# Will this change to a Trainium2 kernel pass its check?

The kernel runs 3 model parts in a row (loftr, wavlm, wan) on the 8 cores of one Trainium2 chip. It is written with Tile and Bass and kept as a source tree under src/, which a build step joins into one file. The check builds it, runs it in the instruction-level simulator with the race detector on, and compares the outputs with a reference. The source before the change passes.

## The change

~~~diff
--- a/src/common/lanes.py
+++ b/src/common/lanes.py
@@ -1,4 +1,5 @@
 from contextlib import contextmanager
+LN_EXP, GELU = "natural_log_exp_and_others", "gelu_apprx_tanh_and_others"
 class Lane:
     def __init__(self, tc, engine, name):
         self.e, self.sem, self.n, self.held = engine, tc.alloc_semaphore(name), 0, []
@@ -30,6 +31,8 @@
         if key not in self._me:
             self._me[key] = engine.partition_id()
         return self._me[key]
+    def table(self, name):
+        self.nc.scalar.preload_act_table_set(name)
     @contextmanager
     def section(self, name, extra=()):
         done = {}
--- a/src/loftr/front.py
+++ b/src/loftr/front.py
@@ -26,9 +26,9 @@
     s.small.up(nc.scalar.dma_start(out=t["l_bv"][0:1, :], in_=ins["loftr_b_v"].unsqueeze(0)), 16)
     s.small.holds(t["l_bias"], t["l_bv"], t["l_vrows"])
     s.rows.holds(t["l_vrows"])
-def later_loads(s, t, ins):
-    for name, src in (("wo", "w_o"), ("wup", "w_mup"), ("wdown", "w_mdown")):
-        s.halves(("l", name), t["l_" + name], ins["loftr_" + src])
+def later_loads(s, t, ins, names):
+    for name in names:
+        s.halves(("l", name), t["l_w" + name.lstrip("m")], ins["loftr_w_" + name])
 def tokens_in(h, s, k, t):
     nc, pe, dve = h.nc, h.pe, h.dve
     bank = h.bank[0]
--- a/src/loftr/layer.py
+++ b/src/loftr/layer.py
@@ -1,4 +1,5 @@
 from src.common import consts, vectors
+from src.common.lanes import GELU, LN_EXP
 from src.loftr import attend, close, front
 def _names(t, *names):
     return [t["l_" + n] for n in names]
@@ -8,6 +9,7 @@
         nc.gpsimd.memset(t["l_qbd"][:, :, :, :], 0.0)
         zeroed = h.pool.up(nc.gpsimd.memset(t["l_v1"][:, :, :], 1.0))
         front.loads(h, s, k, t, ins)
+        h.table(LN_EXP)
         h.dve.wait(*s.at["eye"])
         h.pe.wait(h.dve, consts.first(h, k))
         x = front.tokens_in(h, s, k, t)
@@ -40,6 +42,7 @@
         mixed = attend.mix(h, k, t, pa, pb)
         x1, x1b = close.project(h, k, t, mixed)
         have = close.second_norm(h, k, t, x1b)
+        h.table(GELU)
         y = close.feed_forward(h, k, t, have)
         h.pe.holds(*_names(t, "got", "sm", "v1", "qbd", "pa", "pb", "mix", "mixT", "x1b", "sq", "h", "hid", "wo", "wup", "wdown", "bias"), *h.bank)
         h.pe.holds(*(k[n] for n in ("ident", "ones", "pick80", "masked")))
--- a/src/schedule.py
+++ b/src/schedule.py
@@ -31,10 +31,11 @@
     y1_all = nc.dram_tensor("y1_all", [8, 64, 768], BF16)
     loftr.opening(h, s, k, l, ins)
     with s.block(h, "stream_loftr"):
-        loftr_front.later_loads(s, l, ins)
+        loftr_front.later_loads(s, l, ins, ("o", "mup"))
     wavlm.zeros(h, k, w)
     exchange.gather(tc, l["l_got"][:, :, :], l["l_send"][:, :])
-    with s.block(h, "stream_wavlm", small=s.late):
+    with s.block(h, "stream_wavlm", gate=l["l_got"], small=s.late):
+        loftr_front.later_loads(s, l, ins, ("mdown",))
         wavlm_loads.loads(s, w, ins)
         wavlm_loads.small_loads(h, s.late, nc.sync, k, w, ins)
         wan_loads.vector_rows(h, s.late, nc.sync, k["rows2"], ins)
@@ -47,44 +48,51 @@
     exchange.gather(tc, w["w_vg"][:, :, :], w["w_vs"][:, :])
     loftr.rows_out(h, k, l)
     with s.block(h, "stream_cross", gate=w["w_vg"], small=s.late):
-        wan_loads.late_small(h, s.late, nc.sync, n, ins)
-        wan_loads.cross_columns(s, n, ins)
         wavlm_loads.ffn_loads(s, w, ins)
         wan_loads.mod_columns(s, n, ins, 0)
+        wan_loads.mod_columns(s, n, ins, 1)
+        wan_loads.late_small(h, s.late, nc.sync, n, ins)
     wavlm.attention(h, s, k, w, l["l_y"], l["l_y"][:, :, 0:NA])
     exchange.gather(tc, flat(w["w_xg"]), flat3(w["w_nb"]))
-    wan.cross_sources(h, k, n)
-    with s.block(h, "stream_mod", gate=w["w_xg"]):
-        wan_loads.mod_columns(s, n, ins, 1)
+    wan.modulation(h, k, n)
+    exchange.gather(tc, n["n_modg"][:, :].rearrange("p (r c) -> p r c", r=8), n["n_msend"][:, :])
+    exchange.quiet_gather(tc, y0_all[:, :, :], l["l_ynat"][:, :], "R p f -> S R p f", w["w_xg"][:, :, :, :])
+    with s.block(h, "stream_slots", gate=w["w_xg"]):
         wan_loads.slot_columns(h, s, n, ins)
-    exchange.quiet_gather(tc, y0_all[:, :, :], l["l_ynat"][:, :], "R p f -> S R p f", w["w_xg"][:, :, :, :])
+        wan_loads.cross_columns(s, n, ins)
     wavlm.feed_forward(h, k, w)
     exchange.scatter(tc, flat(w["w_parts"]), flat(w["w_part"]))
-    exchange.gather(tc, n["n_kv2g"][:, :, :, :, :].rearrange("p t a r c -> p (t a) r c"), flat(n["n_kvs2"], "p t a c -> p (t a) c"), "R p j c -> S p j R c")
-    wan.modulation(h, k, n)
+    wan.spread(h, k, n)
+    wan.fold(h, n, range(0, 4))
+    wan.mem_columns(h, k, n)
     with s.block(h, "stream_o", gate=w["w_parts"]):
         wan_loads.square(s, n, ins, "o", range(0, 3))
     wavlm.finish(h, k, w)
     wan.input_norm(h, k, n, w)
-    exchange.gather(tc, n["n_modg"][:, :].rearrange("p (r c) -> p r c", r=8), n["n_msend"][:, :])
     exchange.gather(tc, flat(n["n_ng"]), flat3(n["n_wn"]))
-    wan.columns(h, k, n)
+    wan.fold(h, n, range(4, 6))
+    wan.cross_project(h, k, n)
     with s.block(h, "stream_cq", gate=n["n_ng"], small=s.late):
         wan_loads.rope_rows(h, s.late, nc.sync, n, ins)
         wan_loads.square(s, n, ins, "o", range(3, 4))
-        wan_loads.square(s, n, ins, "cq", range(0, 3))
-    wan.rope_tables(h, k, n)
+        wan_loads.square(s, n, ins, "cq", range(0, 2))
     wan.queries_keys(h, k, n)
     exchange.gather(tc, n["n_sg"][:, :], n["n_srow"][:, :], "R p f -> S (R p) f")
-    wan.cross_keys(h, k, n)
+    exchange.quiet_gather(
+        tc, n["n_kv2g"][:, :, :, :, :].rearrange("p t a r c -> p (t a) r c"), flat(n["n_kvs2"], "p t a c -> p (t a) c"),
+        "R p j c -> S p j R c", n["n_sg"][:, :])
+    wan.rope_tables(h, k, n)
     wan.values_rope(h, k, n)
+    with s.block(h, "stream_co", gate=n["n_sg"]):
+        wan_loads.square(s, n, ins, "cq", range(2, 4))
+        wan_loads.square(s, n, ins, "co", range(0, 2))
     wan.self_attention(h, k, n)
     exchange.scatter(tc, flat(n["n_recv"]), flat(n["n_send"]))
+    wan.cross_keys(h, k, n)
     wan.zeros(h, n)
     wavlm.rows_out(h, k, w)
-    with s.block(h, "stream_co", gate=n["n_recv"]):
-        wan_loads.square(s, n, ins, "cq", range(3, 4))
-        wan_loads.square(s, n, ins, "co", range(0, 4))
+    with s.block(h, "stream_ffn", gate=n["n_recv"]):
+        wan_loads.square(s, n, ins, "co", range(2, 4))
     wan.token_stages(h, k, n, w)
     with s.block(h, "stream_ffn"):
         wan_loads.feed_forward(s, n, ins)
--- a/src/wan/layer.py
+++ b/src/wan/layer.py
@@ -1,4 +1,5 @@
 from src.common import ffn
+from src.common.lanes import GELU, LN_EXP
 from src.wan import close, crosskv, mod, qkv, rope, selfatt, tokens
 from src.wan.config import B_UP, KA, KB, KT, QA, QB, UP_ROWS, UP_TILES
 def _names(t, *ns):
@@ -6,6 +7,7 @@
 def cond(h, k, t):
     with h.section("wan_cond"):
         mod.silu(h, k, t)
+        h.table(LN_EXP)
         h.act.holds(t["n_mods"], k["vecs2"])
         h.dve.holds(*_names(t, "sc", "mods"), k["vecs2"])
 def modulation(h, k, t):
@@ -13,24 +15,33 @@
         mod.columns(h, k, t, h.bank[7])
         h.pe.holds(*_names(t, "wmod", "sc"), h.bank[7])
         h.dve.holds(t["n_msend"], k["vecs2"], h.bank[7])
-def cross_sources(h, k, t):
+def mem_columns(h, k, t):
     with h.section("wan_mem"):
         crosskv.turn_mem(h, k, t, h.bank[0:3])
+        h.pe.holds(*_names(t, "mem", "memT"), k["ident"], *h.bank[0:3])
+        h.act.holds(t["n_memT"], h.bank[1])
+        h.dve.holds(t["n_memT"], h.bank[0], h.bank[2])
+def cross_project(h, k, t):
+    with h.section("wan_cross_project"):
         crosskv.project(h, k, t, h.bank[3:5])
-        h.pe.holds(*_names(t, "mem", "memT", "wckv", "bckv"), k["ident"], k["ones"], *h.bank[0:5])
-        h.act.holds(*_names(t, "memT", "kvs2"), *h.bank[0:5])
-        h.dve.holds(*_names(t, "memT", "kvs2"), *h.bank[0:5])
+        h.pe.holds(*_names(t, "memT", "wckv", "bckv"), k["ones"], *h.bank[3:5])
+        h.act.holds(t["n_kvs2"], h.bank[4])
+        h.dve.holds(t["n_kvs2"], h.bank[3])
 def cross_keys(h, k, t):
     with h.section("wan_keys"):
         crosskv.keys(h, k, t, h.bank[0:3])
         h.pe.holds(t["n_kv2g"], k["ident"], *h.bank[0:3])
         h.act.holds(*_names(t, "kv2g", "junk", "r2", "gg", "k2T"), *h.bank[0:3])
         h.dve.holds(*_names(t, "kv2g", "gg", "r2", "k2T"), k["vecs2"], *h.bank[0:3])
-def columns(h, k, t):
+def spread(h, k, t):
+    with h.section("wan_spread"):
+        mod.slot_bias(h, k, t, h.bank[5], mod.spread(h, t))
+        h.pe.holds(*_names(t, "raw", "mod0"), h.bank[5])
+        h.dve.holds(*_names(t, "mod0", "modg", "mods", "bslot"), k["vecs2"], h.bank[5])
+def fold(h, t, rows):
     with h.section("wan_fold"):
-        mod.fold(h, k, t, h.bank[3], mod.spread(h, t))
-        h.pe.holds(*_names(t, "raw", "mod0"), h.bank[3])
-        h.dve.holds(*_names(t, "raw", "mod0", "modg", "mods", "wf", "junk32", "bslot"), k["vecs2"], h.bank[3])
+        mod.fold(h, t, rows)
+        h.dve.holds(*_names(t, "raw", "mods", "wf", "junk32"))
 def rope_tables(h, k, t):
     with h.section("wan_tables"):
         rope.tables(h, k, t, h.bank[4:6])
@@ -75,6 +86,7 @@
         tokens.cross(h, k, t, q)
         x3b = tokens.cross_output(h, k, t)
         tokens.second_norm(h, k, t, x3b)
+        h.table(GELU)
         h.pe.holds(*_names(t, "recv", "mixB", "wo", "bias", "x2b", "wcq", "sq", "q2p", "k2T", "p2", "pT2", "kv2g", "cmix", "wco", "x3b"))
         h.pe.holds(k["pick64"], k["ones"], k["ident"], *h.bank)
         h.act.holds(*_names(t, "x2", "x2b", "sq", "rs", "p2", "neg", "tot", "pT2", "cmix", "x3", "x3b", "c"), *h.bank)
--- a/src/wan/mod.py
+++ b/src/wan/mod.py
@@ -26,7 +26,7 @@
     for at in (SCALE1, SCALE2):
         ins = nc.vector.tensor_scalar(m[:, at : at + 12], g[:, at : at + 12], 1.0, None, ALU.add)
     return dve.up(ins)
-def fold(h, k, t, bank, ready):
+def slot_bias(h, k, t, bank, ready):
     nc, pe, dve = h.nc, h.pe, h.dve
     pe.wait(dve, ready)
     for slot in range(6):
@@ -35,17 +35,16 @@
                 bank[:, slot : slot + 1], lhsT=t["n_raw"][:, kk, slot, :], rhs=t["n_mod0"][:, kk : kk + 1],
                 start=kk == 0, stop=kk == 11,
             )
-    done = pe.up(ins)
-    dve.wait(dve, ready)
+    dve.wait(pe, pe.up(ins))
+    return dve.up(nc.vector.tensor_tensor(t["n_bslot"][:, 0:6], bank[:, 0:6], k["vecs2"][:, B_SLOT : B_SLOT + 6], ALU.add))
+def fold(h, t, rows):
+    nc, dve = h.nc, h.dve
     tmp = t["n_junk32"]
-    for kk in range(6):
+    for kk in rows:
         top, low = (t["n_raw"][:, i, :, :].rearrange("p s c -> p (s c)") for i in (kk, 6 + kk))
         dve.then(nc.vector.tensor_scalar(tmp[:, :], low, t["n_mods"][:, SCALE1 + 6 + kk : SCALE1 + 7 + kk], None, ALU.mult))
-        ins = nc.vector.scalar_tensor_tensor(
+        dve.then(nc.vector.scalar_tensor_tensor(
             t["n_wf"][:, kk, :, :].rearrange("p s c -> p (s c)"), top, t["n_mods"][:, SCALE1 + kk : SCALE1 + kk + 1], tmp[:, :],
             ALU.mult, ALU.add,
-        )
-        dve.then(ins)
-    dve.wait(pe, done)
-    return dve.up(nc.vector.tensor_tensor(t["n_bslot"][:, 0:6], bank[:, 0:6], k["vecs2"][:, B_SLOT : B_SLOT + 6], ALU.add))
+        ))
 
--- a/src/wavlm/layer.py
+++ b/src/wavlm/layer.py
@@ -1,4 +1,5 @@
 from src.common import ffn, vectors
+from src.common.lanes import GELU, LN_EXP
 from src.wan.config import ROWS_USED
 from src.wavlm import attend, close, qkv
 from src.wavlm.config import B_UP, FF_TILES, KT
@@ -25,6 +26,7 @@
         used = [*h.bank[0:5], *h.bank[6:8]]
         attend.window_attention(h, s, k, t)
         close.project(h, k, t, view)
+        h.table(GELU)
         h.pe.holds(*_names(t, "kg", "qbd", "pos", "p", "vn", "pT", "mixT", "wo", "bias", "x1b", "sq"), *used)
         h.pe.holds(*(k[n] for n in ("ident", "flip", "pick64", "ones")))
         h.act.holds(*_names(t, "p", "pT", "neg", "sum", "mixT", "x1", "x1b", "c", "sq", "rs", "n", "nb"), *used)
@@ -33,6 +35,7 @@
     with h.section("wavlm_ffn"):
         bias = k["vecs2"][:, B_UP : B_UP + FF_TILES]
         have = ffn.up(h, x=t["w_xg"], w=t["w_wup"], bias=bias, hid=t["w_hid"], kt=KT, tiles=FF_TILES, rows=128, banks=h.bank[0:2])
+        h.table(LN_EXP)
         ffn.down(h, hid=t["w_hid"], w=t["w_wdown"], send=t["w_part"], tiles=FF_TILES, rows=128, nt=KT, banks=h.bank[2:8], have=have)
         h.pe.holds(*_names(t, "xg", "wup", "wdown", "hid"), *h.bank)
         h.act.holds(*_names(t, "hid", "part"), k["vecs2"], *h.bank)
~~~

## Review

The change reorders src/schedule.py, splits wan folds and cross projections, and adds activation table preloads. This first look reads the schedule before the change: in what order do the sections, the gathers and the stream blocks stand?

~~~text
$ cat -n src/schedule.py | sed -n '1,80p'
1	from src.common import consts, exchange
2	from src.common.arena import Arena, BF16
3	from src.common.lanes import Hands, Lane
4	from src.common.stream import Stream
5	from src.loftr import front as loftr_front
6	from src.loftr import layer as loftr
7	from src.loftr import plan as loftr_plan
8	from src.loftr.config import NA, NB
9	from src.wan import layer as wan
10	from src.wan import loads as wan_loads
11	from src.wan import plan as wan_plan
12	from src.wavlm import layer as wavlm
13	from src.wavlm import plan as wavlm_plan
14	from src.wavlm import qkv as wavlm_loads
15	def flat(t, pattern="p a b c -> p a (b c)"):
16	    return t[:, :, :, :].rearrange(pattern)
17	def flat3(t):
18	    return t[:, :, :].rearrange("p a b -> p (a b)")
19	def run(tc, ins, outs):
20	    nc = tc.nc
21	    arena = Arena(nc)
22	    h = Hands(tc)
23	    s = Stream(tc)
24	    s.small, s.rows, s.late, s.v = (Lane(tc, None, n) for n in ("small", "rows", "late", "v"))
25	    k = arena.plan(consts.ROWS)
26	    l, w, n = arena.plan(loftr_plan.ROWS), arena.plan(wavlm_plan.ROWS), arena.plan(wan_plan.ROWS)
27	    ins = {name: v[:] for name, v in ins.items()}
28	    ins["table"] = nc.inline_tensor(consts.table_data(), name="table_in")[:, :]
29	    ins["percore"] = nc.inline_tensor(consts.per_core_data().reshape(8 * 128, consts.PER_CORE), name="percore_in")[:, :]
30	    y0_all = nc.dram_tensor("y0_all", [8, 80, 768], BF16)
31	    y1_all = nc.dram_tensor("y1_all", [8, 64, 768], BF16)
32	    loftr.opening(h, s, k, l, ins)
33	    with s.block(h, "stream_loftr"):
34	        loftr_front.later_loads(s, l, ins)
35	    wavlm.zeros(h, k, w)
36	    exchange.gather(tc, l["l_got"][:, :, :], l["l_send"][:, :])
37	    with s.block(h, "stream_wavlm", small=s.late):
38	        wavlm_loads.loads(s, w, ins)
39	        wavlm_loads.small_loads(h, s.late, nc.sync, k, w, ins)
40	        wan_loads.vector_rows(h, s.late, nc.sync, k["rows2"], ins)
41	    loftr.inside(h, k, l)
42	    loftr.closing(h, k, l)
43	    wavlm.vector_table(h, k, w)
44	    wan.cond(h, k, n)
45	    wavlm.project(h, s, k, w, l["l_y"], l["l_y"][:, :, 0:NA])
46	    exchange.gather(tc, flat(w["w_kg"]), flat3(w["w_ks"]))
47	    exchange.gather(tc, w["w_vg"][:, :, :], w["w_vs"][:, :])
48	    loftr.rows_out(h, k, l)
49	    with s.block(h, "stream_cross", gate=w["w_vg"], small=s.late):
50	        wan_loads.late_small(h, s.late, nc.sync, n, ins)
51	        wan_loads.cross_columns(s, n, ins)
52	        wavlm_loads.ffn_loads(s, w, ins)
53	        wan_loads.mod_columns(s, n, ins, 0)
54	    wavlm.attention(h, s, k, w, l["l_y"], l["l_y"][:, :, 0:NA])
55	    exchange.gather(tc, flat(w["w_xg"]), flat3(w["w_nb"]))
56	    wan.cross_sources(h, k, n)
57	    with s.block(h, "stream_mod", gate=w["w_xg"]):
58	        wan_loads.mod_columns(s, n, ins, 1)
59	        wan_loads.slot_columns(h, s, n, ins)
60	    exchange.quiet_gather(tc, y0_all[:, :, :], l["l_ynat"][:, :], "R p f -> S R p f", w["w_xg"][:, :, :, :])
61	    wavlm.feed_forward(h, k, w)
62	    exchange.scatter(tc, flat(w["w_parts"]), flat(w["w_part"]))
63	    exchange.gather(tc, n["n_kv2g"][:, :, :, :, :].rearrange("p t a r c -> p (t a) r c"), flat(n["n_kvs2"], "p t a c -> p (t a) c"), "R p j c -> S p j R c")
64	    wan.modulation(h, k, n)
65	    with s.block(h, "stream_o", gate=w["w_parts"]):
66	        wan_loads.square(s, n, ins, "o", range(0, 3))
67	    wavlm.finish(h, k, w)
68	    wan.input_norm(h, k, n, w)
69	    exchange.gather(tc, n["n_modg"][:, :].rearrange("p (r c) -> p r c", r=8), n["n_msend"][:, :])
70	    exchange.gather(tc, flat(n["n_ng"]), flat3(n["n_wn"]))
71	    wan.columns(h, k, n)
72	    with s.block(h, "stream_cq", gate=n["n_ng"], small=s.late):
73	        wan_loads.rope_rows(h, s.late, nc.sync, n, ins)
74	        wan_loads.square(s, n, ins, "o", range(3, 4))
75	        wan_loads.square(s, n, ins, "cq", range(0, 3))
76	    wan.rope_tables(h, k, n)
77	    wan.queries_keys(h, k, n)
78	    exchange.gather(tc, n["n_sg"][:, :], n["n_srow"][:, :], "R p f -> S (R p) f")
79	    wan.cross_keys(h, k, n)
80	    wan.values_rope(h, k, n)
~~~

This look reads src/common/arena.py: how does plan turn the rows into byte offsets?

~~~text
$ cat -n src/common/arena.py | sed -n '1,60p'
1	from concourse import mybir
2	BF16, F32 = mybir.dt.bfloat16, mybir.dt.float32
3	SIZES = dict(W1=73728, W2=46080, WM=27648, WF=9216, CK=16384, AC=38912)
4	def region_starts():
5	    at, out = 0, {}
6	    for name, size in SIZES.items():
7	        out[name] = at
8	        at += size
9	    return out, at
10	STARTS, TOTAL = region_starts()
11	class Arena:
12	    def __init__(self, nc):
13	        self.nc = nc
14	        self.base = -(-nc.sbuf_base // 32) * 32
15	        self.fence = nc.alloc_sbuf_tensor("arena", [128, TOTAL], mybir.dt.uint8, align_bytes=32)
16	        self.placed = {}
17	    def place(self, name, shape, dtype, region, offset=0):
18	        size = mybir.dt.size(dtype)
19	        for n in shape[1:]:
20	            size *= n
21	        assert offset % 32 == 0 and offset + size <= SIZES[region], (name, offset, size, region)
22	        t = self.nc.alloc_sbuf_tensor_at(name, list(shape), dtype, offset=self.base + STARTS[region] + offset)
23	        self.placed[name] = t
24	        return t
25	    def plan(self, rows):
26	        return {name: self.place(name, shape, dtype, region, offset) for name, shape, dtype, region, offset in rows}
~~~

The moved sections of src/wan/layer.py need their tensors placed. This look reads src/wan/plan.py: at which bytes do n_raw, n_wf, n_wckv, n_mem, n_kvs2, n_wmod and n_wco lie?

~~~text
$ cat -n src/wan/plan.py | sed -n '1,80p'
1	from src.common.arena import BF16, F32
2	ROWS = [
3	    ("n_wmod", [128, 12, 1152], BF16, "W1", 36864),
4	    ("n_wo", [128, 12, 1536], BF16, "W1", 0),
5	    ("n_wcq", [128, 12, 1536], BF16, "W1", 36864),
6	    ("n_wco", [128, 12, 1536], BF16, "W2", 0),
7	    ("n_wup", [128, 12, 560], BF16, "W1", 0),
8	    ("n_wdown", [112, 5, 1536], BF16, "W1", 13440),
9	    ("n_hg", [128, 8, 12, 64], BF16, "W1", 36864),
10	    ("n_part", [128, 8, 12, 64], BF16, "W1", 49152),
11	    ("n_parts", [128, 8, 12, 64], BF16, "W1", 61440),
12	    ("n_raw", [128, 12, 6, 128], BF16, "WM", 0),
13	    ("n_wckv", [128, 12, 384], BF16, "WM", 18432),
14	    ("n_wf", [128, 6, 6, 128], BF16, "WF", 0),
15	    ("n_mem", [128, 2, 1536], BF16, "W1", 18432),
16	    ("n_memT", [128, 12, 256], BF16, "W1", 24576),
17	    ("n_junk", [128, 1536], BF16, "W2", 27648),
18	    ("n_junk32", [128, 768], F32, "W2", 30720),
19	    ("n_kvs2", [128, 2, 2, 192], BF16, "W1", 64512),
20	    ("n_kv2g", [128, 2, 2, 8, 192], BF16, "AC", 0),
21	    ("n_k2T", [128, 12, 256], BF16, "AC", 12288),
22	    ("n_modg", [128, 72], F32, "CK", 15456),
23	    ("n_mods", [128, 72], F32, "CK", 15744),
24	    ("n_sc", [128, 12], BF16, "CK", 16032),
25	    ("n_mod0", [128, 12], BF16, "CK", 16064),
26	    ("n_bslot", [128, 8], F32, "CK", 16096),
27	    ("n_msend", [128, 9], F32, "CK", 16160),
28	    ("n_gg", [128, 12], F32, "CK", 16224),
29	    ("n_r2", [128, 2], F32, "CK", 16288),
30	    ("n_bias", [12, 4, 128], BF16, "CK", 7264),
31	    ("n_bckv", [1, 384], BF16, "CK", 8544),
32	    ("n_wn", [128, 6, 64], BF16, "AC", 29888),
33	    ("n_ng", [128, 8, 6, 64], BF16, "W2", 18432),
34	    ("n_csn", [128, 12, 64], BF16, "AC", 35264),
35	    ("n_dup", [128, 12, 128], BF16, "W2", 24576),
36	    ("n_cs", [128, 2, 768], BF16, "WM", 24576),
37	    ("n_kq", [128, 1792], BF16, "WM", 0),
38	    ("n_rot", [128, 1792], BF16, "WM", 3584),
39	    ("n_sqr", [128, 2, 512], BF16, "WM", 7168),
40	    ("n_t1", [128, 512], BF16, "WM", 9216),
41	    ("n_t2", [128, 512], BF16, "WM", 10240),
42	    ("n_rk", [128, 512], F32, "WM", 11264),
43	    ("n_p", [128, 3, 512], BF16, "WM", 13312),
44	    ("n_v", [128, 4, 256], BF16, "WM", 16384),
45	    ("n_pT", [128, 4, 768], BF16, "WM", 18432),
46	    ("n_srow", [1, 1024], BF16, "AC", 25280),
47	    ("n_sg", [8, 1024], BF16, "AC", 31424),
48	    ("n_neg", [128, 6], F32, "AC", 23296),
49	    ("n_tot", [128, 6], F32, "AC", 23328),
50	    ("n_rq", [128, 6], F32, "AC", 23360),
51	    ("n_send", [128, 8, 2, 64], BF16, "AC", 18432),
52	    ("n_recv", [128, 8, 2, 64], BF16, "AC", 20480),
53	    ("n_mixB", [128, 4, 64], BF16, "AC", 22784),
54	    ("n_x2", [128, 12, 64], F32, "W2", 36864),
55	    ("n_x2b", [128, 12, 64], BF16, "W2", 39936),
56	    ("n_x3", [128, 12, 64], F32, "W2", 41472),
57	    ("n_x3b", [128, 12, 64], BF16, "W2", 44544),
58	    ("n_q2p", [128, 6, 4, 64], BF16, "WM", 0),
59	    ("n_p2", [128, 6, 256], BF16, "WM", 3072),
60	    ("n_pT2", [128, 12, 128], BF16, "WM", 6144),
61	    ("n_cmix", [128, 12, 64], BF16, "WM", 9216),
62	    ("n_c", [128, 12, 64], F32, "WM", 10752),
63	    ("n_sq", [128, 12, 64], BF16, "WM", 13824),
64	    ("n_n", [128, 12, 64], BF16, "WM", 15360),
65	    ("n_h3", [128, 12, 64], BF16, "WM", 16896),
66	    ("n_rs", [128, 64], F32, "AC", 22528),
67	    ("n_hid", [112, 5, 512], BF16, "WM", 18432),
68	    ("n_y", [128, 12, 64], BF16, "WM", 0),
69	    ("n_ynat", [128, 768], BF16, "WM", 3072),
70	    ("n_yall", [128, 8, 768], BF16, "AC", 0),
71	]
~~~

The wan plan puts n_mem at W1 18432, n_memT at W1 24576 and n_wo at W1 0, while n_kvs2 lies at W1 64512 inside n_wcq. This look reads src/wan/loads.py: which rows do mod_columns, slot_columns, cross_columns and square write?

~~~text
$ cat -n src/wan/loads.py | sed -n '1,50p'
1	from concourse import bass
2	from src.common.stream import weight_view
3	from src.wan.config import B_MOD, B_SLOT, B_UP, COND, G_CK, G_CQ, G_SLOT
4	def slots(me):
5	    return (me // 2) * 3 + (me % 2) * 2, (me // 2) * 3 + 1
6	def vector_rows(h, lane, engine, rows, ins):
7	    def up(dst, src):
8	        lane.up(engine.dma_start(out=dst, in_=src), 16)
9	    def lines(name):
10	        return ins["wan_" + name].rearrange("(n p) -> n p", p=128)
11	    up(rows[COND : COND + 12, :], ins["wan_cond"].rearrange("o (n p) -> (o n) p", p=128))
12	    up(rows[B_MOD : B_MOD + 9, :], lines("b_mod"))
13	    heads = slots(h.me(engine))
14	    for i, name in enumerate(("b_q", "b_k", "b_v")):
15	        for j in range(2):
16	            up(rows[B_SLOT + 2 * i + j : B_SLOT + 2 * i + j + 1, :], lines(name)[bass.ds(heads[j], 1), :])
17	    for i, name in enumerate(("g_qn", "g_kn")):
18	        for j in range(2):
19	            up(rows[G_SLOT + 2 * i + j : G_SLOT + 2 * i + j + 1, :], lines(name)[bass.ds(heads[j], 1), :])
20	    up(rows[G_CQ : G_CQ + 12, :], lines("g_cqn"))
21	    up(rows[G_CK : G_CK + 12, :], lines("g_ckn"))
22	    up(rows[B_UP : B_UP + 5, 0:112], ins["wan_b_up"].rearrange("(n p) -> n p", p=112))
23	def cross_columns(s, t, ins):
24	    s.halves(("n", "mem"), t["n_mem"], ins["wan_mem"], parts=1)
25	    for i, name in enumerate(("w_ck", "w_cv")):
26	        s.load(t["n_wckv"][:, :, i * 192 : i * 192 + 192], weight_view(ins["wan_" + name]), t["n_wckv"])
27	def mod_columns(s, t, ins, part):
28	    src = weight_view(ins["wan_w_mod"])
29	    rows = slice(6 * part, 6 * part + 6)
30	    s.load(t["n_wmod"][:, rows, :], src[:, rows, :], t["n_wmod"])
31	def slot_columns(h, s, t, ins):
32	    heads = slots(h.me(h.nc.sync))
33	    for i, name in enumerate(("w_q", "w_k", "w_v")):
34	        for j in range(2):
35	            src = weight_view(ins["wan_" + name])[:, :, bass.ds(heads[j] * 128, 128)]
36	            s.load(t["n_raw"][:, :, 2 * i + j, :], src, t["n_raw"])
37	def square(s, t, ins, name, parts):
38	    src = weight_view(ins["wan_w_" + name])
39	    for i in parts:
40	        rows = slice(3 * i, 3 * i + 3)
41	        s.load(t["n_w" + name][:, rows, :], src[:, rows, :], t["n_w" + name])
42	def feed_forward(s, t, ins):
43	    s.load(t["n_wup"][:, :, :], weight_view(ins["wan_w_up"]), t["n_wup"])
44	    s.load(t["n_wdown"][:, :, :], ins["wan_w_down"].rearrange("(k p) n -> p k n", p=112), t["n_wdown"])
45	def late_small(h, lane, engine, t, ins):
46	    for i, name in enumerate(("b_o", "b_cq", "b_co", "b_down")):
47	        lane.up(engine.dma_start(out=t["n_bias"][:, i, :], in_=ins["wan_" + name].rearrange("(n p) -> n p", p=128)), 16)
48	    for i, name in enumerate(("b_ck", "b_cv")):
49	        lane.up(engine.dma_start(out=t["n_bckv"][0:1, i * 192 : i * 192 + 192], in_=ins["wan_" + name].unsqueeze(0)), 16)
50	    lane.holds(t["n_bias"], t["n_bckv"])
~~~

Loads lines 37 to 41 put parts 0 to 2 of n_wo on rows 0 to 8 of 3072 bytes each: row 8 covers W1 24576 to 27648, where n_memT starts. This look asks the pages on Tile and Bass: which passages in docs speak of reads of memory that another tensor holds or that nothing wrote?

~~~text
$ grep -rnE '(stale|uninitiali[sz]ed|unwritten|overwritten|another tensor|other tensor|alloc_sbuf_tensor_at|overlap)' docs
(library or docs, not printed)
~~~

This look reads src/wan/crosskv.py: which accesses to n_memT, n_mem, n_wckv, n_kvs2 and the banks do turn_mem, project and keys make?

~~~text
$ cat -n src/wan/crosskv.py | sed -n '1,70p'
1	import math
2	from concourse import mybir
3	from src.common import norms
4	from src.wan.config import D, EPS, G_CK, G_CQ
5	ALU, ACT = mybir.AluOpType, mybir.ActivationFunctionType
6	BF16 = mybir.dt.bfloat16
7	def turn_mem(h, k, t, banks):
8	    nc, pe, act, dve = h.nc, h.pe, h.act, h.dve
9	    for b, bank in enumerate(banks):
10	        view = bank[:, :].bitcast(BF16)
11	        for i in range(4):
12	            for tt in range(2):
13	                at = i * 256 + tt * 128
14	                src = t["n_mem"][:, tt, (b * 4 + i) * 128 : (b * 4 + i) * 128 + 128]
15	                ins = nc.tensor.transpose(view[:, at : at + 128], src, k["ident"][:, :])
16	        turned = pe.up(ins)
17	        lane, copy = (act, nc.scalar.copy) if b % 2 else (dve, nc.vector.tensor_copy)
18	        lane.wait(pe, turned)
19	        have = lane.up(copy(t["n_memT"][:, b * 4 : b * 4 + 4, :], view.rearrange("p (k r) -> p k r", r=256)))
20	        pe.wait(lane, have)
21	def project(h, k, t, banks):
22	    nc, pe, act, dve = h.nc, h.pe, h.act, h.dve
23	    for tt, bank in enumerate(banks):
24	        out = bank[:, 0:384]
25	        nc.tensor.matmul(out, lhsT=k["ones"][0:1, :], rhs=t["n_bckv"][0:1, :], start=True, stop=False)
26	        for kk in range(12):
27	            ins = nc.tensor.matmul(out, lhsT=t["n_memT"][:, kk, tt * 128 : tt * 128 + 128], rhs=t["n_wckv"][:, kk, :], start=False, stop=kk == 11)
28	        done = pe.up(ins)
29	        lane, copy = (act, nc.scalar.copy) if tt else (dve, nc.vector.tensor_copy)
30	        lane.wait(pe, done)
31	        lane.up(copy(t["n_kvs2"][:, tt, :, :], out.rearrange("p (a c) -> p a c", a=2)))
32	def keys(h, k, t, banks):
33	    nc, pe, act, dve = h.nc, h.pe, h.act, h.dve
34	    vecs = k["vecs2"]
35	    dve.up(nc.vector.tensor_tensor(t["n_gg"][:, :], vecs[:, G_CQ : G_CQ + 12], vecs[:, G_CK : G_CK + 12], ALU.mult))
36	    gains = dve.n
37	    for tt in range(2):
38	        src = t["n_kv2g"][:, tt, 0, :, :].rearrange("p r c -> p (r c)")
39	        act.then(nc.scalar.activation(t["n_junk"][:, :], src, ACT.Square, accum_out=t["n_r2"][:, tt : tt + 1]))
40	    scale = norms.rsqrt(h, t["n_r2"][:, :], t["n_r2"][:, :], 1.0 / D, EPS)
41	    dve.wait(act, scale)
42	    for tt in range(2):
43	        src = t["n_kv2g"][:, tt, 0, :, :].rearrange("p r c -> p (r c)")
44	        ins = nc.vector.tensor_scalar(src, src, t["n_r2"][:, tt : tt + 1], None, ALU.mult)
45	    pe.wait(dve, dve.up(ins))
46	    act.wait(dve, gains)
47	    free = {}
48	    for b in range(3):
49	        bank = banks[b]
50	        view = bank[:, :].bitcast(BF16)
51	        for i in range(4):
52	            head = b * 4 + i
53	            for tt in range(2):
54	                src = t["n_kv2g"][:, tt, 0, :, :].rearrange("p r c -> p (r c)")[:, head * 128 : head * 128 + 128]
55	                ins = nc.tensor.transpose(view[:, i * 256 + tt * 128 : i * 256 + tt * 128 + 128], src, k["ident"][:, :])
56	        turned = pe.up(ins)
57	        lane = act if b % 2 else dve
58	        lane.wait(pe, turned)
59	        for i in range(4):
60	            head = b * 4 + i
61	            out, src, g = t["n_k2T"][:, head, :], view[:, i * 256 : i * 256 + 256], t["n_gg"][:, head : head + 1]
62	            if lane is act:
63	                ins = nc.scalar.activation(out, src, ACT.Copy, scale=g)
64	            else:
65	                ins = nc.vector.tensor_scalar(out, src, g, None, ALU.mult)
66	        lane.up(ins)
~~~

Crosskv line 27 has PE read n_memT rows 0 to 11, and line 19 fills it. The docs grep pointed to docs/trainium-docs/programming-models/02-tile.md, where line 154 is on aliases. What order does Tile give aliased accesses at section edges?

~~~text
$ cat -n docs/trainium-docs/programming-models/02-tile.md | sed -n '140,180p'
(library or docs, not printed)
~~~

For sections with `done=`, line 154 of the page takes tensors that alloc_sbuf_tensor_at placed on shared bytes under different names as aliases, unless the kernel builds its own handle for one; outside a section's body and at its edges, Tile orders accesses to them as it does overlapping accesses to one tensor. In the changed program order, stream_o writes n_wo before cross_project reads n_memT. Does any library file check that a read's bytes were last written under the same tensor's name?

~~~text
$ grep -rnE '(last written|written through|written by another|foreign|reads? of (memory|bytes) (of|that)|stale read|alias(es|ed)?.*(read|write)|no longer hold|overlap-kill|lost its)' lib/concourse
(library or docs, not printed)
~~~

The grep of lib/concourse pointed to bass_interp_rust.pyi line 461, a comment on the tensor through which bytes were last written. Does the simulator stop at a read of n_memT bytes last written through n_wo, and under what conditions?

~~~text
$ cat -n lib/concourse/bass_interp_rust.pyi | sed -n '448,480p'
(library or docs, not printed)
~~~

The comment there says that, with the option at its default, a read of bytes that are unwritten or were last written through another tensor raises. This look reads src/wan/qkv.py: do the banks 4 and 5 of queries_keys hold anything past the section, now that rope_tables writes them afterwards?

~~~text
$ cat -n src/wan/qkv.py | sed -n '1,70p'
1	from concourse import bass, mybir
2	from src.wan.config import G_SLOT, KA, KB, QA, QB, VA
3	ALU, ACT = mybir.AluOpType, mybir.ActivationFunctionType
4	AT = {KA: 0, KB: 512, QA: 1024, QB: 1536}
5	WIDTH = {KA: 512, KB: 512, QA: 512, QB: 256}
6	def project(h, k, t):
7	    nc, pe, act, dve = h.nc, h.pe, h.act, h.dve
8	    ng, wf = t["n_ng"], t["n_wf"]
9	    half = h.me(nc.tensor) % 2
10	    cols = k["cols"]
11	    squares, have, sums = {}, {}, []
12	    rows = {KA: h.bank[4], KB: h.bank[4], QA: h.bank[5], QB: h.bank[5]}
13	    def add_squares(slot):
14	        sq = t["n_sqr"][:, order.index(slot) % 2, 0 : WIDTH[slot]]
15	        pe.wait(act, squares[slot])
16	        out = rows[slot]
17	        if slot == QB:
18	            for i in range(2):
19	                ins = nc.tensor.matmul(
20	                    out[0:1, i * 256 : i * 256 + 256], lhsT=cols[:, 2 + i : 3 + i], rhs=sq, start=False, stop=True, skip_group_check=True)
21	        else:
22	            which = 1 if slot == KB else 0
23	            ins = nc.tensor.matmul(
24	                out[0:1, :], lhsT=cols[:, which : which + 1], rhs=sq, start=slot != KB, stop=slot == KB, skip_group_check=True)
25	        sums.append(pe.up(ins))
26	    order = [KA, KB, QA, QB]
27	    for i, slot in enumerate(order):
28	        n = WIDTH[slot]
29	        out = h.bank[i][:, 0:n]
30	        for kk in range(6):
31	            rhs = ng[:, bass.ds(half * 4, 4), kk, :] if slot == QB else ng[:, :, kk, :]
32	            ins = nc.tensor.matmul(out, lhsT=wf[:, kk, slot, :], rhs=rhs, start=kk == 0, stop=kk == 5)
33	        done = pe.up(ins)
34	        if i:
35	            add_squares(order[i - 1])
36	        act.wait(pe, done)
37	        if i >= 2:
38	            act.wait(pe, sums[i - 2])
39	        squares[slot] = act.up(nc.scalar.activation(t["n_sqr"][:, i % 2, 0:n], out, ACT.Square, bias=t["n_bslot"][:, slot : slot + 1]))
40	        dve.wait(act, squares[slot])
41	        have[slot] = dve.up(nc.vector.tensor_scalar(
42	            t["n_kq"][:, AT[slot] : AT[slot] + n], out, t["n_bslot"][:, slot : slot + 1],
43	            k["vecs2"][:, G_SLOT + slot : G_SLOT + slot + 1], ALU.add, ALU.mult))
44	    add_squares(QB)
45	    act.wait(pe, sums[1])
46	    act.up(nc.scalar.copy(t["n_srow"][0:1, 0:512], h.bank[4][0:1, :]))
47	    act.holds(t["n_srow"], at=act.n)
48	    dve.wait(pe, sums[3])
49	    dve.up(nc.vector.tensor_copy(t["n_srow"][0:1, 512:1024], h.bank[5][0:1, :]))
50	    dve.holds(t["n_srow"], at=dve.n)
51	    return have
52	def values(h, t):
53	    nc, pe, act, dve = h.nc, h.pe, h.act, h.dve
54	    for b in range(2):
55	        bank = h.bank[6 + b]
56	        for r in range(4 * b, 4 * b + 4):
57	            out = bank[(r % 2) * 64 : (r % 2) * 64 + 64, ((r // 2) % 2) * 256 : ((r // 2) % 2) * 256 + 256]
58	            for kk in range(6):
59	                ins = nc.tensor.matmul(
60	                    out, lhsT=t["n_ng"][:, r, kk, :], rhs=t["n_wf"][:, kk, VA : VA + 2, :], start=kk == 0, stop=kk == 5,
61	                    skip_group_check=True,
62	                )
63	        done = pe.up(ins)
64	        lane, copy = (act, nc.scalar.copy) if b else (dve, nc.vector.tensor_copy)
65	        lane.wait(pe, done)
66	        lane.up(copy(t["n_v"][:, 2 * b : 2 * b + 2, :], bank[:, :].rearrange("p (a c) -> p a c", a=2)))
~~~

qkv.py lines 46 and 49 copy banks 4 and 5 out inside queries_keys, and the wan plan keeps n_sc and n_modg in CK. Which wavlm rows share CK with n_modg?

~~~text
$ cat -n src/wavlm/plan.py | sed -n '1,40p'
1	from src.common.arena import BF16, F32
2	ROWS = [
3	    ("w_wk", [128, 6, 768], BF16, "W2", 0),
4	    ("w_wv", [128, 6, 768], BF16, "W2", 9216),
5	    ("w_wq", [128, 6, 768], BF16, "W2", 18432),
6	    ("w_wo", [128, 6, 768], BF16, "W2", 27648),
7	    ("w_wup", [128, 6, 384], BF16, "W2", 36864),
8	    ("w_wdown", [128, 3, 768], BF16, "W2", 41472),
9	    ("w_bias", [6, 5, 128], BF16, "CK", 10336),
10	    ("w_bv", [1, 768], BF16, "CK", 11616),
11	    ("w_mixT", [128, 6, 64], BF16, "CK", 13152),
12	    ("w_vs", [64, 768], BF16, "CK", 13920),
13	    ("w_pos", [128, 6, 256], BF16, "WF", 0),
14	    ("w_qbd", [128, 6, 2, 64], BF16, "WF", 3072),
15	    ("w_vn", [128, 2, 768], BF16, "WF", 4608),
16	    ("w_vg", [64, 8, 768], BF16, "AC", 0),
17	    ("w_kg", [128, 8, 6, 64], BF16, "AC", 12288),
18	    ("w_ks", [128, 6, 64], BF16, "AC", 18432),
19	    ("w_neg", [128, 6], F32, "AC", 19200),
20	    ("w_sum", [128, 6], F32, "AC", 19232),
21	    ("w_x1", [128, 6, 64], F32, "AC", 19456),
22	    ("w_x1b", [128, 6, 64], BF16, "AC", 20992),
23	    ("w_rs", [128, 64], F32, "AC", 21760),
24	    ("w_sq", [128, 6, 64], BF16, "AC", 22016),
25	    ("w_p", [128, 6, 256], BF16, "AC", 25280),
26	    ("w_pT", [128, 12, 128], BF16, "AC", 28352),
27	    ("w_c", [128, 6, 64], F32, "AC", 31424),
28	    ("w_n", [128, 6, 64], F32, "AC", 32960),
29	    ("w_nb", [128, 6, 64], BF16, "AC", 34496),
30	    ("w_hid", [128, 3, 512], BF16, "AC", 35264),
31	    ("w_xg", [128, 8, 6, 64], BF16, "W2", 0),
32	    ("w_part", [128, 8, 6, 64], BF16, "W2", 6144),
33	    ("w_parts", [128, 8, 6, 64], BF16, "W2", 12288),
34	    ("w_x2", [128, 6, 64], F32, "AC", 25280),
35	    ("w_x2b", [128, 6, 64], BF16, "AC", 26816),
36	    ("w_y", [128, 6, 64], BF16, "AC", 27584),
37	    ("w_ynat", [64, 768], BF16, "AC", 28352),
38	]
~~~

Which lines in src write or read n_memT, n_wo, n_mem and n_wckv?

~~~text
$ grep -rnE 'n_memT|n_wo"|n_mem"|"memT"|n_w" \+|"wo"|n_wckv' src
src/wan/tokens.py:26:    done = matmul.square(h, banks=h.bank[2:4], w=t["n_wo"], x=mix, bias=t["n_bias"][:, 0, :], pick=k["pick64"])
src/wan/layer.py:17:    with h.section("wan_mem"):
src/wan/layer.py:20:        h.pe.holds(*_names(t, "mem", "memT", "wckv", "bckv"), k["ident"], k["ones"], *h.bank[0:5])
src/wan/layer.py:21:        h.act.holds(*_names(t, "memT", "kvs2"), *h.bank[0:5])
src/wan/layer.py:22:        h.dve.holds(*_names(t, "memT", "kvs2"), *h.bank[0:5])
src/wan/layer.py:78:        h.pe.holds(*_names(t, "recv", "mixB", "wo", "bias", "x2b", "wcq", "sq", "q2p", "k2T", "p2", "pT2", "kv2g", "cmix", "wco", "x3b"))
src/wan/crosskv.py:14:                src = t["n_mem"][:, tt, (b * 4 + i) * 128 : (b * 4 + i) * 128 + 128]
src/wan/crosskv.py:19:        have = lane.up(copy(t["n_memT"][:, b * 4 : b * 4 + 4, :], view.rearrange("p (k r) -> p k r", r=256)))
src/wan/crosskv.py:27:            ins = nc.tensor.matmul(out, lhsT=t["n_memT"][:, kk, tt * 128 : tt * 128 + 128], rhs=t["n_wckv"][:, kk, :], start=False, stop=kk == 11)
src/wan/plan.py:4:    ("n_wo", [128, 12, 1536], BF16, "W1", 0),
src/wan/plan.py:13:    ("n_wckv", [128, 12, 384], BF16, "WM", 18432),
src/wan/plan.py:15:    ("n_mem", [128, 2, 1536], BF16, "W1", 18432),
src/wan/plan.py:16:    ("n_memT", [128, 12, 256], BF16, "W1", 24576),
src/wan/loads.py:24:    s.halves(("n", "mem"), t["n_mem"], ins["wan_mem"], parts=1)
src/wan/loads.py:26:        s.load(t["n_wckv"][:, :, i * 192 : i * 192 + 192], weight_view(ins["wan_" + name]), t["n_wckv"])
src/wan/loads.py:41:        s.load(t["n_w" + name][:, rows, :], src[:, rows, :], t["n_w" + name])
src/wavlm/layer.py:28:        h.pe.holds(*_names(t, "kg", "qbd", "pos", "p", "vn", "pT", "mixT", "wo", "bias", "x1b", "sq"), *used)
src/loftr/layer.py:44:        h.pe.holds(*_names(t, "got", "sm", "v1", "qbd", "pa", "pb", "mix", "mixT", "x1b", "sq", "h", "hid", "wo", "wup", "wdown", "bias"), *h.bank)
src/loftr/front.py:30:    for name, src in (("wo", "w_o"), ("wup", "w_mup"), ("wdown", "w_mdown")):
~~~

The grep over src gave n_memT's accesses as crosskv.py lines 19 and 27, and n_wo's loads at loads.py line 41. It showed no reload of n_memT. The stub's comment describes a read check by tensor, on by default. Does the changed kernel stop on the n_memT read in cross_project?

## Verdict

1. The change splits cross_sources. mem_columns fills n_memT before stream_o; cross_project reads it after stream_o, behind input_norm and the n_ng gather.
2. plan.py puts n_memT at W1 24576 to 30720 (12 x 256 x 2 bytes) and n_wo at W1 0, with rows of 1536 x 2 = 3072 bytes. stream_o loads parts 0 to 2; loads.py lines 40 and 41 make part 2 rows 6 to 8, so row 8 covers 24576 to 27648. These are n_memT rows 0 to 5, of 512 bytes each.
3. Before, cross_sources turned and projected in one section, ahead of stream_o. Now the program order is: n_memT write, n_wo load, n_memT read at crosskv.py line 27. A race is unlikely, but if the accesses run in that order, the read meets n_wo's bytes in rows 0 to 5.
4. bass_interp_rust.pyi lines 461 to 463: by default a read raises if its bytes are unwritten or if another tensor was the last to write them; the option is switched off where a run does not test the values of its data. The check's own setting was not seen.
5. Closed: qkv.py lines 46 and 49 empty banks 4 and 5 before rope_tables; n_modg at CK 15456 clears w_vs, which ends at 13920 + 1536 = 15456; n_kvs2 at W1 64512 lies in n_wcq row 9, part 3, which now loads in stream_co, after the quiet gather in program order.
6. Open: repeated section names and preload timing, weighed as small. Step 3 weighs most: bad read.

Forecast: bad read.

## The check

~~~text
tile_stack_loftr_wavlm_wan.py: 36 modules, 1764 lines
E   concourse.bass_interp.WorkerFailure: Worker process crashed during simulation: 1 (exit code 1), 2 (exit code 1), 3 (exit code 1), 4 (exit code 1), 5 (exit code 1), 6 (exit code 1), 7 (exit code 1), 8 (exit code 1)
E   Worker 1 raised RuntimeError: Attempt to read data for sbuf tensor timed_kernel/n_memT_191 (id: 104) accessed memory that's potentially conflicting with
E     - timed_kernel/n_wo_179 (debug: Some(OpDebugInfo(OpDebugInfoData { op_name: None, tensorizer_id: None, filename: Some("tile_stack_loftr_wavlm_wan.py"), lineno: Some(25), bass_funcname: Some("common_arena__Arena.place"), kernel_name: Some("test_tile_stack_loftr_wavlm_wan:timed_kernel"), 
E    [len(self.mem_ids) = 158]
E   caused by RuntimeError: in instruction I-1707: OpDebugInfo(OpDebugInfoData { op_name: None, tensorizer_id: None, filename: Some("tile_stack_loftr_wavlm_wan.py"), lineno: Some(890), bass_funcname: Some("wan_crosskv__project"), kernel_name: Some("test_tile_stack_loftr_wavlm_wan:timed_kernel"), 
E   (The other workers' errors are in this exception's `raised`, and on stderr.)
1 failed
~~~

## Finding the cause

The message names n_memT read through project against n_wo, as step 3 of the verdict weighed most. The patch would move part 2 of n_wo behind cross_project. Which lines of src/schedule.py now load parts of n_wo and n_wcq, and where do mem_columns, cross_project and the n_kvs2 gather stand?

~~~text
$ grep -rnE 'square\(|s\.block\(|mem_columns|cross_project|n_kvs2|cross_columns|token_stages|cross_keys|fold\(' src/schedule.py
33:    with s.block(h, "stream_loftr"):
37:    with s.block(h, "stream_wavlm", gate=l["l_got"], small=s.late):
50:    with s.block(h, "stream_cross", gate=w["w_vg"], small=s.late):
60:    with s.block(h, "stream_slots", gate=w["w_xg"]):
62:        wan_loads.cross_columns(s, n, ins)
66:    wan.fold(h, n, range(0, 4))
67:    wan.mem_columns(h, k, n)
68:    with s.block(h, "stream_o", gate=w["w_parts"]):
69:        wan_loads.square(s, n, ins, "o", range(0, 3))
73:    wan.fold(h, n, range(4, 6))
74:    wan.cross_project(h, k, n)
75:    with s.block(h, "stream_cq", gate=n["n_ng"], small=s.late):
77:        wan_loads.square(s, n, ins, "o", range(3, 4))
78:        wan_loads.square(s, n, ins, "cq", range(0, 2))
82:        tc, n["n_kv2g"][:, :, :, :, :].rearrange("p t a r c -> p (t a) r c"), flat(n["n_kvs2"], "p t a c -> p (t a) c"),
86:    with s.block(h, "stream_co", gate=n["n_sg"]):
87:        wan_loads.square(s, n, ins, "cq", range(2, 4))
88:        wan_loads.square(s, n, ins, "co", range(0, 2))
91:    wan.cross_keys(h, k, n)
94:    with s.block(h, "stream_ffn", gate=n["n_recv"]):
95:        wan_loads.square(s, n, ins, "co", range(2, 4))
96:    wan.token_stages(h, k, n, w)
97:    with s.block(h, "stream_ffn"):
~~~

The grep showed stream_o at lines 68 and 69 with parts 0 to 2 of n_wo, cross_project at line 74, and stream_cq at lines 75 to 78 after it. The open question for this run: does the kernel pass once part 2 loads in stream_cq?

The message names a read of n_memT in wan_crosskv project that met bytes of n_wo. The new src/schedule.py calls mem_columns at line 67, which fills n_memT at W1 24576 to 30720. stream_o at lines 68 and 69 then loads parts 0 to 2 of n_wo, and row 8 of part 2 covers W1 24576 to 27648. cross_project at line 74 reads n_memT rows 0 to 5 there. So in program order the load stands between the fill and the read. The change set it off by moving the projection behind stream_o while line 69 kept range(0, 3). Parts 0 and 1 end at 2 x 9216 = 18432, where n_mem begins, so part 2 can move to stream_cq, behind cross_project.

~~~diff
--- a/src/schedule.py
+++ b/src/schedule.py
@@ -66,7 +66,7 @@
     wan.fold(h, n, range(0, 4))
     wan.mem_columns(h, k, n)
     with s.block(h, "stream_o", gate=w["w_parts"]):
-        wan_loads.square(s, n, ins, "o", range(0, 3))
+        wan_loads.square(s, n, ins, "o", range(0, 2))
     wavlm.finish(h, k, w)
     wan.input_norm(h, k, n, w)
     exchange.gather(tc, flat(n["n_ng"]), flat3(n["n_wn"]))
@@ -74,7 +74,7 @@
     wan.cross_project(h, k, n)
     with s.block(h, "stream_cq", gate=n["n_ng"], small=s.late):
         wan_loads.rope_rows(h, s.late, nc.sync, n, ins)
-        wan_loads.square(s, n, ins, "o", range(3, 4))
+        wan_loads.square(s, n, ins, "o", range(2, 4))
         wan_loads.square(s, n, ins, "cq", range(0, 2))
     wan.queries_keys(h, k, n)
     exchange.gather(tc, n["n_sg"][:, :], n["n_srow"][:, :], "R p f -> S (R p) f")
~~~

The kernel likely passes: n_memT stays whole until cross_project has read it, and both later parts of n_wo load in stream_cq ahead of token_stages. A second conflict elsewhere in the moved loads is possible but was not found on the lines read.

~~~text
tile_stack_loftr_wavlm_wan.py: 36 modules, 1764 lines
Relative error of output 0 in the simulator: 3.018e-03
Relative error of output 1 in the simulator: 8.437e-03
Relative error of output 2 in the simulator: 8.072e-03
1 passed
~~~

The fix was run again with one part left out at a time (lines of the changed kernel):
- src/schedule.py:69: needed; without it: E   concourse.bass_interp.WorkerFailure: Worker process crashed during simulation: 1 (exit code 1), 2 (exit code 1), 3 (exit code 1), 4 (exit code 1), 5 (exit code 1), 6 (exit code 1), 7 (exit code 1)
- src/schedule.py:77: needed; without it: E   concourse.bass_interp.WorkerFailure: Worker process crashed during simulation: 1 (exit code 1), 2 (exit code 1), 3 (exit code 1), 4 (exit code 1), 5 (exit code 1), 6 (exit code 1), 7 (exit code 1)

## Why

In src/wan/plan.py, n_memT starts at W1 24576, inside n_wo, whose row 8 covers 24576 to 27648. In the changed src/schedule.py, mem_columns filled n_memT, stream_o then loaded parts 0 to 2 of n_wo (rows 0 to 8), and cross_project read n_memT afterwards. The failing check named that read, in wan_crosskv__project, as potentially conflicting with n_wo. With part 2 moved to stream_cq, behind cross_project, the kernel passed. Without the edit at line 69 part 2 stood in stream_o too, and without the one at line 77 in no block; workers crashed both times, in lines that name no tensor.

In both versions that passed, part 2 of n_wo came after the cross projection's read of n_memT in src/schedule.py; in the version that failed with the named conflict, it came between n_memT's fill and that read.

Read before the verdict: src/schedule.py:1-80, src/common/arena.py:1-60, src/wan/plan.py:1-80, src/wan/loads.py:1-50, src/wan/crosskv.py:1-70, docs/trainium-docs/programming-models/02-tile.md:140-180, lib/concourse/bass_interp_rust.pyi:448-480, src/wan/qkv.py:1-70, src/wavlm/plan.py:1-40.
